# Will this change to a Trainium2 kernel pass its check?

The kernel runs 3 model parts in a row (bitnet, griffin, tinyllama) on the 8 cores of one Trainium2 chip. It is written with Tile and Bass and kept as a source tree under src/, which a build step joins into one file. The check builds it, runs it in the instruction-level simulator with the race detector on, and compares the outputs with a reference. The source before the change passes.

## The change

~~~diff
--- a/src/bitnet/layer.py
+++ b/src/bitnet/layer.py
@@ -77,7 +77,7 @@
     with exchange(k, hidden, 5) as ex:
         rstd = Rstd(k, "b_n2", handover.rows, D, power=1)
         ffn.up(k, ex, hidden, handover.chunks, rstd, w["b_wg"], w["b_wu"], rest)
-    w.window(IN_DOWN, sent="b_hid_mine3")
+    w.window(IN_DOWN, "b_hid_mine3")
     handover = HandOver(k, ("g_x_mine", "g_sq", "g_x", "g_row", "g_rows"), 2)
     with exchange(k, handover.outs) as ex:
         def done(i, y):
@@ -86,7 +86,7 @@
             if i == 1:
                 handover.send_squares(ex)
         y = ffn.down(k, hidden, w["b_wd"], x1, done)
-    w.window(IN_BRANCHES, handover.rows)
+    w.window(IN_BRANCHES, "g_x_mine1")
     return y, handover
 def run(k, after_keys, meanwhile):
     x, gain, table, mask = load(k)
@@ -94,13 +94,13 @@
     after_keys()
     hT, rstd = turned_input(k, x, gain)
     chunks = attention(k, hT, rstd, table, mask)
-    k.stream.window(AFTER_HEAD, sent="b_mix_mine0")
-    k.stream.window(AFTER_MIX, chunks[2][:, 0, :])
+    k.stream.window(AFTER_HEAD, "b_mix_mine0")
+    k.stream.window(AFTER_MIX, "b_mix_mine2")
     xT = embed.turn_own_input(k, *own)
     k.vectors.turn(k)
     handover = HandOver(k, ("b_x1_mine", "b_sq", "b_x1g", "b_row", "b_rows"), 3)
     with exchange(k, handover.outs) as ex:
         x1 = wo.output_projection(k, ex, handover, chunks, k.stream["b_wo"], xT)
-    k.stream.window(IN_UP, handover.rows)
+    k.stream.window(IN_UP, "b_x1_mine2")
     return feed_forward(k, x1, handover, meanwhile)
 
--- a/src/common/stream.py
+++ b/src/common/stream.py
@@ -1,10 +1,7 @@
 from src.common.base import BF, P
-from src.common.exchange import reads_gathered
 RING = 24
 def weight_plan(name, tiles, columns, parts, born, dies):
     return [(f"{name}_{i}", [P, n, columns], BF, born, dies) for i, (_, n) in enumerate(cut(tiles, parts))]
-def landed_plan(windows: dict):
-    return [(f"landed{n}", [1, 8], dtype, 0, 99) for n, dtype in windows.items()]
 def cut(tiles, parts):
     step = -(-tiles // parts)
     return [(first, min(step, tiles - first)) for first in range(0, tiles, step)]
@@ -35,13 +32,11 @@
             self.issue(tile, makers[i](tile))
             weight.tiles.append(tile)
             weight.step = weight.tiles[0].shape[1]
-    def window(self, n, after=None, sent=None):
+    def window(self, n, sent=None):
         if sent is not None:
             tile = self.k.arena.made[sent]
-            self.k.nc.sync.dma_start(out=tile[0:1, 0:8], in_=self.k.zeros[0:1, 0:8])
-        if after is not None:
-            tile = self.k.tile(f"landed{n}")
-            reads_gathered(self.k, self.k.nc.sync.dma_start(out=tile[:], in_=after[0:1, 0:8]))
+            at = (slice(0, 1), *[0] * (len(tile.shape) - 2), slice(0, 8))
+            self.k.nc.sync.dma_start(out=tile[at], in_=self.k.zeros[0:1, 0:8])
         for item in self.windows[n]:
             self.load(item)
     def __getitem__(self, name: str):
--- a/src/griffin/ffn.py
+++ b/src/griffin/ffn.py
@@ -15,32 +15,34 @@
 def activate(r):
     def steps(s, job, ready):
         nc, (a, b, c, mine) = s.k.nc, job.tiles
-        s.wait(nc.vector, *ready)
-        gate = s.signal(nc.vector.tensor_tensor(a[:], job.gate.view, r[:], op=OP.mult), "dve")
-        lift = s.signal(nc.vector.tensor_tensor(c[:], job.lift.view, r[:], op=OP.mult), "dve")
-        s.wait(nc.scalar, gate)
-        gelu = s.signal(nc.scalar.activation(b[:], a[:], AF.Gelu_apprx_tanh), "act")
-        s.wait(nc.vector, gelu, lift)
-        return s.signal(nc.vector.tensor_tensor(mine[:], b[:], c[:], op=OP.mult), "dve")
+        s.wait(nc.scalar, s.signal(nc.vector.tensor_tensor(a[:], job.gate_view, r[:], op=OP.mult), "dve"))
+        s.wait(nc.vector, s.signal(nc.scalar.activation(b[:], a[:], AF.Gelu_apprx_tanh), "act"))
+        scaled = s.signal(nc.vector.tensor_tensor(c[:], b[:], r[:], op=OP.mult), "dve")
+        s.wait(nc.vector, *ready, scaled)
+        return s.signal(nc.vector.tensor_tensor(mine[:], job.lift.view, c[:], op=OP.mult), "dve")
     return steps
 def start_up(k, chunks, rstd, wg, wup):
-    (first, rest), jobs = chunk_sources(chunks), []
-    for i in range(4):
-        bank = k.arena.bank("gu")
-        outputs = [Output(bank[:, n * T : (n + 1) * T], w, HIDDEN_COLUMNS[i], fresh=n == 0) for n, w in enumerate((wg, wup))]
+    first, rest = chunk_sources(chunks)
+    banks = [k.arena.bank("gu") for _ in range(6)]
+    gates = [Output(banks[i // 2][:, i % 2 * T : (i % 2 + 1) * T], wg, HIDDEN_COLUMNS[i], i % 2 == 0) for i in range(4)]
+    lifts = [Output(banks[2 + i][:, 0:T], wup, HIDDEN_COLUMNS[i]) for i in range(4)]
+    for gate in gates:
+        gate.add(k, first, False)
+    gates[0].add(k, rest, True)
+    rstd.totals()
+    for gate in gates[1:]:
+        gate.add(k, rest, True)
+    r = rstd.spread()
+    lifts[0].add(k, first + rest, True)
+    jobs = []
+    for i, (gate, lift) in enumerate(zip(gates, lifts)):
         tiles = [k.tile(name) for name in (*(f"g_h_{n}{i}" for n in "abc"), f"g_hid_mine{i}")]
-        jobs.append(Job(*outputs, first + rest if i > 1 else None, tiles, [bank]))
-    for job in jobs[:2]:
-        for out in (job.gate, job.lift):
-            out.add(k, first, False)
-    rstd.totals()
-    for job in jobs[:2]:
-        for out in (job.gate, job.lift):
-            out.add(k, rest, True)
-    return jobs, rstd.spread()
-def finish_up(k, ex, gathered, chunks, started, wg, wup):
+        jobs.append(Job(None, lift, first + rest if i else None, tiles, [banks[2 + i], *(banks[:2] if i == 3 else [])]))
+        jobs[i].gate_view = gate.view
+    return jobs, r
+def finish_up(k, ex, gathered, chunks, started, wup):
     jobs, r = started
-    run(k, "g_up", jobs, activate(r), [*wg.tiles, *wup.tiles, *chunks, r])
+    run(k, "g_up", jobs, activate(r), [*wup.tiles, *chunks, r])
     for job, chunk in zip(jobs, gathered):
         ex.gather(chunk[:], job.tiles[3][:])
 def down(k, chunks, weights, x1):
--- a/src/griffin/layer.py
+++ b/src/griffin/layer.py
@@ -5,7 +5,7 @@
 from src.common.warm import keep_warm
 from src.griffin import branches, ffn, gates
 from src.griffin.config import D
-from src.windows import IN_DOWN2, IN_GATES, IN_PROJECT, IN_UP2
+from src.windows import IN_DOWN2, IN_GATES, IN_OUT, IN_PROJECT, IN_UP2
 def run(k, y0, handover, rates, conv, between, outs, send_piece, send_next):
     w, x = k.stream, [y0[i][:, 0:256] for i in range(2)]
     gathered = [k.tile(f"g_u{i}") for i in range(2)]
@@ -15,31 +15,32 @@
         own_u, side = branches.branches(k, ex, gathered, handover.chunks, rstd, w["g_wu"], w["g_wy"], conv)
         between()
         send_piece(ex, 0)
-    w.window(IN_GATES, gathered[1][:, 0, :])
+    w.window(IN_GATES, "g_u_mine1")
     gates.load_table(k, 0, AF.Exp)
     keep_warm(k, 3.0)
     z = [k.tile(f"g_z{i}") for i in range(2)]
     with exchange(k, [*z, *outs]) as ex:
         gates.recurrence(k, ex, z, gathered, w["g_wr"], w["g_wi"], own_u, side, rates)
         send_piece(ex, 1)
+    w.window(IN_OUT, "g_z_mine1")
     keep_warm(k, 9.5)
     handover = HandOver(k, ("g_x1_mine", "g_sq1_", "g_x1g", "g_row1", "g_rows1"), 2)
     with exchange(k, [*handover.outs, *outs]) as ex:
         x1 = ffn.output_projection(k, ex, handover, z, w["g_wo"], x)
         send_piece(ex, 2)
         send_piece(ex, 3)
-    w.window(IN_UP2, handover.rows)
+    w.window(IN_UP2, "g_x1_mine1")
     hidden = [k.tile(f"g_hid{i}") for i in range(4)]
     keep_warm(k, 3.5)
     started = ffn.start_up(k, handover.chunks, Rstd(k, "g_n2", handover.rows, D), w["g_wg"], w["g_wup"])
     with exchange(k, hidden) as ex:
-        ffn.finish_up(k, ex, hidden, handover.chunks, started, w["g_wg"], w["g_wup"])
-    w.window(IN_DOWN2, hidden[3][:, 0, :])
+        ffn.finish_up(k, ex, hidden, handover.chunks, started, w["g_wup"])
+    w.window(IN_DOWN2, "g_hid_mine3")
     gathered = k.tile("t_x")
     keep_warm(k, 3.0)
     with exchange(k, [gathered]) as ex:
         y = ffn.down(k, hidden, w["g_wd"], x1)
         send_next(ex, gathered, y)
-    w.window(IN_PROJECT, gathered[:, 0, 0, :])
+    w.window(IN_PROJECT, "t_x_mine")
     return y, gathered
 
--- a/src/schedule.py
+++ b/src/schedule.py
@@ -7,7 +7,7 @@
 from src.common.arena import Arena
 from src.common.kernel import Kernel
 from src.common.outputs import store_on_first
-from src.common.stream import Stream, landed_plan
+from src.common.stream import Stream
 from src.griffin import branches, gates
 from src.griffin import layer as griffin
 from src.griffin import result as out1
@@ -18,8 +18,8 @@
 from src.tinyllama import layer as tinyllama
 from src.tinyllama import weights as tinyllama_weights
 from src.tinyllama.plan import PLAN as TINYLLAMA
-from src.windows import LANDED, WINDOWS
-PLAN = [*consts.PLAN, *warm.PLAN, *landed_plan(LANDED), *vectors.plan(VECTOR_ROWS), *BITNET, *GRIFFIN, *TINYLLAMA]
+from src.windows import WINDOWS
+PLAN = [*consts.PLAN, *warm.PLAN, *vectors.plan(VECTOR_ROWS), *BITNET, *GRIFFIN, *TINYLLAMA]
 LOADS = [*bitnet_weights.LOADS, *griffin_weights.LOADS, *tinyllama_weights.LOADS]
 def layers(k):
     made = {}
--- a/src/windows.py
+++ b/src/windows.py
@@ -1,5 +1,4 @@
-from src.common.base import BF, F32
-(START, AFTER_HEAD, AFTER_MIX, IN_UP, IN_DOWN, IN_BRANCHES, IN_GATES, IN_UP2, IN_DOWN2, IN_PROJECT) = range(10)
+START, AFTER_HEAD, AFTER_MIX, IN_UP, IN_DOWN, IN_BRANCHES, IN_GATES, IN_OUT, IN_UP2, IN_DOWN2, IN_PROJECT = range(11)
 WINDOWS = [
     ["b_wk", "b_wv", "b_wq", "b_wo", "b_wg:3"],
     ["b_wg:2"],
@@ -7,10 +6,10 @@
     ["b_wu:3", "b_wd"],
     ["g_wu"],
     ["g_wy", "g_wr", "g_wi"],
-    ["g_wo", "g_wg:4"],
-    ["g_wup", "g_wd", "t_wq", "t_kp_raw"],
-    ["t_wk", "t_wv"],
+    ["g_wo", "g_wg"],
+    ["g_wup:2"],
+    ["g_wup:2", "g_wd"],
+    ["t_kp_raw", "t_wk", "t_wv", "t_wq"],
     ["t_vp_raw", "t_wo"],
 ]
-LANDED = {n: BF for n in (AFTER_MIX, IN_GATES, IN_DOWN2, IN_PROJECT)} | {n: F32 for n in (IN_UP, IN_BRANCHES, IN_UP2)}
 
~~~

## Review

The diff makes start_up in src/griffin/ffn.py take six banks named "gu" where the old loop took four, and it hands banks to Job objects. Where is "gu" defined, how many banks does it have, and which lines use arena.bank or the Job class?

~~~text
$ grep -rnE '"gu"|\bbank\(|Job\(|class Output|class Job|\.banks|import .*(Job|Output)' src
src/griffin/gates.py:2:from src.common.linear import Output
src/griffin/gates.py:38:    outputs = [Output(k.arena.bank("ri")[:, 0:T], w, c) for w in (wr, wi) for c in OWN_COLUMNS]
src/griffin/ffn.py:2:from src.common.gated import Job, run
src/griffin/ffn.py:3:from src.common.linear import Output, waves
src/griffin/ffn.py:11:    outputs = [Output(k.arena.bank("go")[:, 0:T], weights, OWN_COLUMNS[i]) for i in range(2)]
src/griffin/ffn.py:29:        bank = k.arena.bank("gu")
src/griffin/ffn.py:32:        jobs.append(Job(*outputs, first + rest if i > 1 else None, tiles, [bank]))
src/griffin/ffn.py:50:    outputs = [Output(k.arena.bank("gd")[:, 0:T], weights, OWN_COLUMNS[i]) for i in range(2)]
src/griffin/branches.py:2:from src.common.linear import Output
src/griffin/branches.py:27:    outputs = [Output(k.arena.bank("uy")[:, 0:T], w, OWN_COLUMNS[i]) for w in (wu, wy) for i in range(2)]
src/schedule.py:1:from src.banks import BANKS
src/banks.py:18:    "gu": (3, 4, 5, 6, 7, 0),
src/common/warm.py:9:    ps = k.arena.bank("warm")
src/common/arena.py:27:        self.sbuf, self.psum, self.banks, self.uses, self.made = sbuf, psum, banks, {}, {}
src/common/arena.py:35:    def bank(self, name: str, dtype=F32):
src/common/arena.py:37:        bank = self.banks[name][n % len(self.banks[name])]
src/common/arena.py:41:        return self.bank(name, BF)
src/common/gated.py:2:class Job:
src/common/gated.py:4:        self.gate, self.lift, self.sources, self.tiles, self.banks = gate, lift, sources, tiles, banks
src/common/gated.py:17:            for tile in (*scratch, *job.banks):
src/common/linear.py:2:class Output:
src/common/norms.py:10:    ps = k.arena.bank("spread") if ps is None else ps
src/common/norms.py:19:    ps = k.arena.bank("sq")
src/common/norms.py:24:        ps, n = k.arena.bank("sq"), view.shape[1]
src/common/norms.py:34:        self.bank = k.arena.bank("tot")
src/tinyllama/angles.py:11:    ps = k.arena.bank("tangle")
src/tinyllama/attend.py:23:        ps = k.arena.bank("ts")
src/tinyllama/attend.py:55:    ps = k.arena.bank("tm")
src/tinyllama/wo.py:14:    ps, y, both = k.arena.bank("two"), k.tile("t_y"), k.tile("t_mix_both")
src/tinyllama/qkv.py:17:    nc, squares, ps, out = k.nc, k.tile("t_sq"), k.arena.bank("trs"), k.tile("t_rstd")
src/tinyllama/qkv.py:25:    ps = k.arena.bank(name)[:MINE, 0 : weights.tiles[0].shape[2]]
src/bitnet/ffn.py:5:from src.common.gated import Job, run
src/bitnet/ffn.py:6:from src.common.linear import Output
src/bitnet/ffn.py:40:    job = Job(gate, lift, sources, tiles, banks)
src/bitnet/ffn.py:47:    banks = [k.arena.bank("gu") for _ in range(6)]
src/bitnet/ffn.py:57:    bank = k.arena.bank("rest")
src/bitnet/attend.py:21:        ps = k.arena.bank("s")
src/bitnet/attend.py:53:    ps = k.arena.bank("mix")
src/bitnet/wo.py:4:from src.common.linear import Output
src/bitnet/wo.py:7:    return [Output(k.arena.bank(name)[:, 0:width], weights, c) for c, width in zip(COLUMNS, (T, T, HALF))]
(41 lines in all)
~~~

"gu" is six banks, (3, 4, 5, 6, 7, 0), at src/banks.py line 18, and src/common/gated.py holds Job and run. The changed activate signals and waits, and job.gate becomes None. In src/common/gated.py, how does run use job.gate, sources, banks, and ready?

~~~text
$ cat -n src/common/gated.py | sed -n '1,60p'
1	from src.common.section import Section
2	class Job:
3	    def __init__(self, gate, lift, sources, tiles, banks):
4	        self.gate, self.lift, self.sources, self.tiles, self.banks = gate, lift, sources, tiles, banks
5	def run(k, name, jobs, activate, reads):
6	    with Section(k, name, ("pe", "act", "dve")) as s:
7	        for job in jobs:
8	            ready = []
9	            if job.sources is not None:
10	                if job.gate is not None:
11	                    job.gate.add(k, job.sources, True, in_section=True)
12	                last = job.lift.add(k, job.sources, True, in_section=True)
13	                ready = [s.signal(last, "pe")]
14	            mark = activate(s, job, ready)
15	            *scratch, result = job.tiles
16	            s.finished(result, mark)
17	            for tile in (*scratch, *job.banks):
18	                s.finished(tile)
19	        for tile in reads:
20	            s.finished(tile)
~~~

run in src/common/gated.py adds only job.lift at line 12 when the gate is None, and calls s.finished on the tiles and banks at lines 16 to 20. Section decides how these are ordered with code outside. Which lines of src/common/section.py hold it?

~~~text
$ grep -rnE . src/common/section.py
1:class Section:
2:    def __init__(self, k, name, engines):
3:        self.k, self.name = k, name
4:        self.sems = {e: k.section_semaphore(e) for e in engines}
5:        self.count = dict.fromkeys(engines, 0)
6:        self.tiles = {}
7:    def __enter__(self):
8:        self.done = {}
9:        self.guard = self.k.tc.tile_critical(name=self.name, done=self.done)
10:        self.guard.__enter__()
11:        return self
12:    def signal(self, inst, engine) -> tuple[str, int]:
13:        inst.then_inc(self.sems[engine], 1)
14:        self.count[engine] += 1
15:        return engine, self.count[engine]
16:    def wait(self, on, *marks):
17:        for engine, value in marks:
18:            on.wait_ge(self.sems[engine], value)
19:    def finished(self, tile, *marks):
20:        for mark in marks or [(engine, None) for engine in self.sems]:
21:            self.tiles.setdefault(mark, []).append(tile)
22:    def __exit__(self, *error):
23:        if error[0] is None:
24:            for engine, total in self.count.items():
25:                assert total, f"{self.name}: {engine} never signals"
26:                ends = self.tiles.pop((engine, None), [])
27:                self.tiles.setdefault((engine, total), []).extend(ends)
28:            for (engine, value), tiles in sorted(self.tiles.items()):
29:                self.done[self.sems[engine], value] = [t[:] for t in tiles]
30:        return self.guard.__exit__(*error)
~~~

src/banks.py line 18 gives "gu" as (3, 4, 5, 6, 7, 0). The added six banks in griffin start_up may meet banks of norms or the warm-up. Which bank numbers do the other names in src/banks.py have, in particular those used by spread, tot, sq and warm?

~~~text
$ cat -n src/banks.py | sed -n '1,60p'
1	BANKS = {
2	    "turn": (0, 1, 2, 3, 4, 5, 6),
3	    "kv": (7, 0, 1),
4	    "vt": (2, 3),
5	    "spread": (4,),
6	    "angle": (5, 6),
7	    "q": (3, 0, 7),
8	    "s": (4, 5, 6, 4, 5, 6, 0, 1),
9	    "pT": (2, 3, 4),
10	    "mix": (1, 7, 5),
11	    "own": (4, 5),
12	    "vec": (5,),
13	    "wo": (7, 0, 6),
14	    "down": (3, 4, 5),
15	    "sq": (1, 2),
16	    "tot": (1,),
17	    "rest": (2,),
18	    "gu": (3, 4, 5, 6, 7, 0),
19	    "y": (2, 3, 4),
20	    "uy": (5, 6, 7, 0),
21	    "ri": (1, 2, 3, 4),
22	    "go": (5, 6),
23	    "gd": (7, 0),
24	    "kT": (2, 3, 4),
25	    "tx": (5,),
26	    "tq": (6,),
27	    "tk": (7,),
28	    "tv": (0,),
29	    "trs": (1,),
30	    "qT": (5,),
31	    "ts": (2, 3, 4, 6),
32	    "tp": (7, 0),
33	    "tm": (1,),
34	    "two": (5,),
35	    "tangle": (2,),
36	    "warm": (3, 2, 1, 0, 0, 2, 3, 3),
37	}
~~~

src/banks.py shows "spread" on bank 4 alone at line 5, "tot" on bank 1 at line 16, and "gu" on 3, 4, 5, 6, 7, 0. If griffin's take of "gu" begins at index 0, its gates 2 and 3 lie in bank 4 while rstd.spread() runs. Does Rstd.spread in src/common/norms.py take that bank?

~~~text
$ grep -rnE . src/common/norms.py
1:from src.common.base import F32, OP, P, token_tiles
2:from src.common.exchange import reads_gathered
3:EPS = 1.0e-6
4:def rstd_columns(k, out, sums, width, power=0):
5:    nc, (n, count) = k.nc, out.shape
6:    nc.vector.tensor_scalar(out, sums, 1.0 / width, EPS, op0=OP.mult, op1=OP.add)
7:    nc.gpsimd.tensor_tensor(out, out, k.consts.powers[:n, power, 0:count], op=OP.pow)
8:def spread(k, out, columns, tokens, diagonal, ps=None):
9:    nc, tiles = k.nc, token_tiles(tokens)
10:    ps = k.arena.bank("spread") if ps is None else ps
11:    for t, (t0, n) in enumerate(tiles):
12:        nc.vector.tensor_scalar(diagonal[:n, t0 : t0 + n], k.consts.ident32[:n, :n], columns[:n, t : t + 1], None, op0=OP.mult)
13:    for t, (t0, n) in enumerate(tiles):
14:        nc.tensor.matmul(ps[:, t0 : t0 + n], k.consts.ones32[:n, :], diagonal[:n, t0 : t0 + n], start=True, stop=True)
15:    nc.scalar.copy(out, ps[:, 0:tokens])
16:def squares_row(k, row, squares):
17:    nc, total = k.nc, row.shape[1]
18:    full = [s for s in squares if s[0].shape[1] == total]
19:    ps = k.arena.bank("sq")
20:    for i, (view, weight) in enumerate(full):
21:        nc.tensor.matmul(ps[0:1, 0:total], weight, view, start=i == 0, stop=i == len(full) - 1)
22:    nc.vector.tensor_copy(row[:], ps[0:1, 0:total])
23:    for view, weight in squares[len(full) :]:
24:        ps, n = k.arena.bank("sq"), view.shape[1]
25:        nc.tensor.matmul(ps[0:1, 0:n], weight, view, start=True, stop=True)
26:        at = k.rank_dve.at(k.rank_dve.half * n, n)
27:        nc.vector.tensor_tensor(row[:, at], row[:, at], ps[0:1, 0:n], op=OP.add)
28:class Rstd:
29:    def __init__(self, k, prefix, rows, width, power=0):
30:        self.k, self.prefix, self.rows, self.width, self.power = k, prefix, rows, width, power
31:        self.tokens = rows.shape[1]
32:    def totals(self):
33:        k, tiles = self.k, token_tiles(self.tokens)
34:        self.bank = k.arena.bank("tot")
35:        ps = self.bank[:, 0:8]
36:        for t, (t0, n) in enumerate(tiles):
37:            total = k.nc.tensor.matmul(ps[:n, t : t + 1], self.rows[:, t0 : t0 + n], k.consts.ones8[:], start=True, stop=True)
38:            reads_gathered(k, total)
39:        self.columns = k.tile(self.prefix + "_cols")
40:        for t, (t0, n) in enumerate(tiles):
(55 lines in all)
~~~

Lines 8 to 10 of src/common/norms.py take bank "spread" only if ps is None, and line 34 stores self.bank from "tot", which is bank 1. The printed lines did not show the method Rstd.spread. Do lines 39 to 55 pass self.bank as ps or leave it out?

~~~text
$ cat -n src/common/norms.py | sed -n '39,55p'
39	        self.columns = k.tile(self.prefix + "_cols")
40	        for t, (t0, n) in enumerate(tiles):
41	            if n == P and t + 1 < len(tiles) and tiles[t + 1][1] == P:
42	                continue
43	            first = 0 if n == P else t
44	            rstd_columns(k, self.columns[:n, first : t + 1], ps[:n, first : t + 1], self.width, self.power)
45	    def spread(self):
46	        k = self.k
47	        out = k.tile(self.prefix + "_r")
48	        spread(k, out[:], self.columns, self.tokens, k.tile(self.prefix + "_diag"), self.bank[:, 64 : 64 + self.tokens])
49	        return out
50	def rstd_plan(prefix, tokens, born, dies):
51	    return [
52	        (prefix + "_cols", [P, 3], F32, born, born),
53	        (prefix + "_diag", [P, tokens], F32, born, born),
54	        (prefix + "_r", [P, tokens], F32, born, dies),
55	    ]
~~~

Line 48 of src/common/norms.py passes self.bank, so spread stays on bank 1 and not on bank 4, which "gu" holds. The second hazard is Stream.window, which now writes zeros into g_u_mine1, g_x_mine1, b_x1_mine2, g_x1_mine1, t_x_mine and others. Where are those tiles made, sized, born, and read after the send?

~~~text
$ grep -rnE '_mine|own_u|\bmine\b|\.made|class HandOver|def send_next|def gather' src
src/griffin/gates.py:51:        trail, mine = k.tile(f"g_trail{i}"), k.tile(f"g_z_mine{i}")
src/griffin/gates.py:53:        k.nc.vector.tensor_tensor(mine[:], trail[:], side[i][:], op=OP.mult)
src/griffin/gates.py:54:        ex.gather(gathered[i][:], mine[:])
src/griffin/layer.py:15:        own_u, side = branches.branches(k, ex, gathered, handover.chunks, rstd, w["g_wu"], w["g_wy"], conv)
src/griffin/layer.py:23:        gates.recurrence(k, ex, z, gathered, w["g_wr"], w["g_wi"], own_u, side, rates)
src/griffin/layer.py:26:    handover = HandOver(k, ("g_x1_mine", "g_sq1_", "g_x1g", "g_row1", "g_rows1"), 2)
src/griffin/result.py:5:    mine = k.tile("g_y_mine")
src/griffin/result.py:10:        evacuate(k, mine[:n, t, :].rearrange("t (p i) -> t i p", i=2), ps[:n, 0:OWN].rearrange("t (i p) -> t i p", i=2))
src/griffin/result.py:11:    return mine
src/griffin/result.py:12:def send(k, ex, out, mine):
src/griffin/result.py:13:    k.nc.gpsimd.tensor_copy(out[:, 0], mine[:])
src/griffin/result.py:14:    ex.to_first(out[:], [(lambda r: out[:, r], mine[:])])
src/griffin/plan.py:18:    *[(f"g_x_mine{i}", [P, T], BF, 5, 6) for i in TWO],
src/griffin/plan.py:29:    *[(f"g_u_mine{i}", [P, T], BF, 6, 7) for i in TWO],
src/griffin/plan.py:32:    *[(f"g_z_mine{i}", [P, T], BF, 7, 8) for i in TWO],
src/griffin/plan.py:35:    *[(f"g_x1_mine{i}", [P, T], BF, 8, 9) for i in TWO],
src/griffin/plan.py:42:    *[(f"g_hid_mine{i}", [P, T], BF, 9, 10) for i in FOUR],
src/griffin/plan.py:45:    ("g_y_mine", [P, 2, OWN], BF, 11, 12),
src/griffin/ffn.py:17:        nc, (a, b, c, mine) = s.k.nc, job.tiles
src/griffin/ffn.py:24:        return s.signal(nc.vector.tensor_tensor(mine[:], b[:], c[:], op=OP.mult), "dve")
src/griffin/ffn.py:31:        tiles = [k.tile(name) for name in (*(f"g_h_{n}{i}" for n in "abc"), f"g_hid_mine{i}")]
src/griffin/branches.py:14:def convolve(k, i, wide, total, mine):
src/griffin/branches.py:23:    last(mine)
src/griffin/branches.py:36:        mine = k.tile(f"g_u_mine{i}")
src/griffin/branches.py:38:        own.append(convolve(k, i, wide[i], total, mine))
src/griffin/branches.py:39:        ex.gather(gathered[i][:], mine[:])
src/common/handover.py:4:class HandOver:
src/common/handover.py:7:        self.mine, self.sq, gathered, row, rows = names
src/common/handover.py:15:        send, square = k.tile(f"{self.mine}{i}"), k.tile(f"{self.sq}{i}")
src/common/arena.py:27:        self.sbuf, self.psum, self.banks, self.uses, self.made = sbuf, psum, banks, {}, {}
src/common/arena.py:33:        self.made[name] = tile = self.sbuf.tile(e.shape, e.dtype, name=name, tag=name, offset=e.offset)
src/common/stream.py:40:            tile = self.k.arena.made[sent]
src/common/exchange.py:15:    def gather(self, dst, src, pattern=GATHER, **sizes):
src/tinyllama/plan.py:18:    ("t_x_mine", [P, 4, SEQUENCES], BF, 10, 11),
src/tinyllama/plan.py:32:    ("t_mix_mine", [P, 4, MINE], BF, 12, 12),
src/tinyllama/attend.py:63:    out = k.tile("t_mix_mine")
src/tinyllama/attend.py:80:    mine = mix(k, pT, new, past, v_row)
src/tinyllama/attend.py:81:    ex.gather(gathered[:], mine[:], "R p h b -> S p R h b")
src/tinyllama/qkv.py:6:    mine = k.tile("t_x_mine")
src/tinyllama/qkv.py:9:        k.nc.vector.tensor_scalar(mine[:, i, :], x, k.vectors("tinyllama_g_a", i), None, op0=OP.mult)
(72 lines in all)
~~~

The result placed g_u_mine, g_x_mine, g_x1_mine and g_hid_mine in src/griffin/plan.py with lives such as 6 to 7, showed made in src/common/arena.py and convolve(..., mine) in src/griffin/branches.py; bitnet lines were cut. In src/common/stream.py, how does load treat ":2" items, which queue and tile are used, and what does RING guard?

~~~text
$ cat -n src/common/stream.py | sed -n '1,60p'
1	from src.common.base import BF, P
2	from src.common.exchange import reads_gathered
3	RING = 24
4	def weight_plan(name, tiles, columns, parts, born, dies):
5	    return [(f"{name}_{i}", [P, n, columns], BF, born, dies) for i, (_, n) in enumerate(cut(tiles, parts))]
6	def landed_plan(windows: dict):
7	    return [(f"landed{n}", [1, 8], dtype, 0, 99) for n, dtype in windows.items()]
8	def cut(tiles, parts):
9	    step = -(-tiles // parts)
10	    return [(first, min(step, tiles - first)) for first in range(0, tiles, step)]
11	class Weight:
12	    def __init__(self, tiles, step):
13	        self.tiles, self.step = tiles, step
14	    def __call__(self, tile, columns=slice(None)):
15	        return self.tiles[tile // self.step][:, tile % self.step, columns]
16	class Stream:
17	    def __init__(self, k, loads, windows):
18	        self.k, self.done, self.count = k, {}, 0
19	        self.sems = [k.tc.alloc_semaphore(f"stream{i}") for i in range(RING)]
20	        self.loads, self.windows = dict(loads), windows
21	        assert set(self.loads) == {n.partition(":")[0] for w in windows for n in w}
22	    def issue(self, tile, pairs, reads=()):
23	        k, sem = self.k, self.sems[self.count % RING]
24	        self.count += 1
25	        with k.tc.tile_critical(name=f"load{self.count}", done={(sem, 16 * len(pairs)): [t[:] for t in (tile, *reads)]}):
26	            for out, in_ in pairs:
27	                k.nc.sync.dma_start(out=out, in_=in_).then_inc(sem, 16)
28	    def load(self, item):
29	        name, _, count = item.partition(":")
30	        makers = self.loads[name](self.k)
31	        weight = self.done.setdefault(name, Weight([], 0))
32	        first = len(weight.tiles)
33	        for i in range(first, first + int(count) if count else len(makers)):
34	            tile = self.k.tile(f"{name}_{i}")
35	            self.issue(tile, makers[i](tile))
36	            weight.tiles.append(tile)
37	            weight.step = weight.tiles[0].shape[1]
38	    def window(self, n, after=None, sent=None):
39	        if sent is not None:
40	            tile = self.k.arena.made[sent]
41	            self.k.nc.sync.dma_start(out=tile[0:1, 0:8], in_=self.k.zeros[0:1, 0:8])
42	        if after is not None:
43	            tile = self.k.tile(f"landed{n}")
44	            reads_gathered(self.k, self.k.nc.sync.dma_start(out=tile[:], in_=after[0:1, 0:8]))
45	        for item in self.windows[n]:
46	            self.load(item)
47	    def __getitem__(self, name: str):
48	        return self.done[name]
49	def by_rows(pieces, parts, pattern="(k p) c -> p k c", **sizes):
50	    views = [(at, v.rearrange(pattern, **(sizes or dict(p=P))), v.shape[1]) for at, v in pieces]
51	    def part(first, n):
52	        return lambda tile: [(tile[:, :, at : at + width], v[:, first : first + n, :]) for at, v, width in views]
53	    return [part(first, n) for first, n in cut(views[0][1].shape[1], parts)]
54	def sliced(weight, parts):
55	    return lambda k: by_rows([(0, k.ins[weight][:, :])], parts)
56	def grouped(weight, group, parts):
57	    def load(k):
58	        view = k.ins[weight].rearrange("(r p i) c -> p r (i c)", p=P, i=group)
59	        ranks = view.shape[1]
60	        def part(first, n):
~~~

In src/common/stream.py ":2" loads the next two parts on nc.sync, and load count modulo RING, 24, picks the semaphore. Moving g_wup to two windows before up-projection opens two hazards: planned lives that begin too late, and semaphores shared 24 loads apart. What lives and part counts do the weight_plan and loader lines give?

~~~text
$ grep -rnE 'weight_plan\(|sliced\(|grouped\(|"[bgt]_[kv]p_raw"|"[bgt]_(wup|wg|wu|wd|wy|wq|wk|wv|wo|wr|wi)",|\("[bgt]_w[a-z]+"' src
src/griffin/plan.py:7:    *weight_plan("g_wu", 16, OWN, 2, 2, 6),
src/griffin/plan.py:8:    *weight_plan("g_wy", 16, OWN, 2, 2, 6),
src/griffin/plan.py:9:    *weight_plan("g_wr", 16, OWN, 2, 3, 7),
src/griffin/plan.py:10:    *weight_plan("g_wi", 16, OWN, 2, 3, 7),
src/griffin/plan.py:11:    *weight_plan("g_wo", 16, OWN, 2, 3, 8),
src/griffin/plan.py:12:    *weight_plan("g_wg", 16, OWN_HIDDEN, 4, 4, 9),
src/griffin/plan.py:13:    *weight_plan("g_wup", 16, OWN_HIDDEN, 4, 5, 9),
src/griffin/plan.py:14:    *weight_plan("g_wd", 32, OWN, 4, 5, 10),
src/griffin/weights.py:3:    ("g_wu", grouped("griffin_w_u", 2, 2)),
src/griffin/weights.py:4:    ("g_wy", grouped("griffin_w_y", 2, 2)),
src/griffin/weights.py:5:    ("g_wr", grouped("griffin_w_r", 2, 2)),
src/griffin/weights.py:6:    ("g_wi", grouped("griffin_w_i", 2, 2)),
src/griffin/weights.py:7:    ("g_wo", grouped("griffin_w_o", 2, 2)),
src/griffin/weights.py:8:    ("g_wg", grouped("griffin_w_mgate", 2, 4)),
src/griffin/weights.py:9:    ("g_wup", grouped("griffin_w_mup", 2, 4)),
src/griffin/weights.py:10:    ("g_wd", grouped("griffin_w_mdown", 4, 4)),
src/windows.py:4:    ["b_wk", "b_wv", "b_wq", "b_wo", "b_wg:3"],
src/windows.py:9:    ["g_wy", "g_wr", "g_wi"],
src/windows.py:10:    ["g_wo", "g_wg:4"],
src/windows.py:11:    ["g_wup", "g_wd", "t_wq", "t_kp_raw"],
src/windows.py:12:    ["t_wk", "t_wv"],
src/windows.py:13:    ["t_vp_raw", "t_wo"],
src/common/stream.py:4:def weight_plan(name, tiles, columns, parts, born, dies):
src/common/stream.py:54:def sliced(weight, parts):
src/common/stream.py:56:def grouped(weight, group, parts):
src/tinyllama/layer.py:6:    kT = cache.turn_keys(k, cache.arrange(k, w["t_kp_raw"], "t_kp"))
src/tinyllama/plan.py:5:    *weight_plan("t_wq", 16, 512, 2, 9, 11),
src/tinyllama/plan.py:6:    *weight_plan("t_wk", 16, 64, 1, 9, 11),
src/tinyllama/plan.py:7:    *weight_plan("t_wv", 16, 64, 1, 9, 11),
src/tinyllama/plan.py:8:    *weight_plan("t_wo", 16, OWN, 1, 10, 13),
src/tinyllama/weights.py:11:    ("t_kp_raw", past("tinyllama_k_past")),
src/tinyllama/weights.py:12:    ("t_vp_raw", past("tinyllama_v_past")),
src/tinyllama/weights.py:13:    ("t_wk", grouped("tinyllama_w_k", 2, 1)),
src/tinyllama/weights.py:14:    ("t_wv", grouped("tinyllama_w_v", 2, 1)),
src/tinyllama/weights.py:15:    ("t_wq", grouped("tinyllama_w_q", 2, 2)),
src/tinyllama/weights.py:16:    ("t_wo", sliced("tinyllama_w_o", 1)),
src/tinyllama/attend.py:76:    past = arrange(k, weights["t_vp_raw"], "t_vp")
src/bitnet/plan.py:33:    *weight_plan("b_wq", TILES, OWN, 4, 0, 2),
src/bitnet/plan.py:34:    *weight_plan("b_wo", TILES, OWN, 4, 0, 3),
src/bitnet/weights.py:48:    ("b_wk", pair_head("bitnet_w_k")),
(46 lines in all)
~~~

g_wup is planned from phase 5 and g_wg from 4, in four parts each, so two times ':2' loads it whole inside its planned life. One open hazard is window(IN_GATES, 'g_u_mine1') before gates.recurrence takes own_u: what does convolve in src/griffin/branches.py return, the mine tile that is zeroed, or another one?

~~~text
$ cat -n src/griffin/branches.py | sed -n '12,48p'
12	        v.tensor_scalar(wide[i][:, 0:3], k.vectors("griffin_b_u", i).to_broadcast([P, 3]), -1.0, None, op0=OP.mult)
13	    return total, wide
14	def convolve(k, i, wide, total, mine):
15	    v, acc = k.nc.vector, [k.tile(f"g_conv{i}_{j}") for j in range(4)]
16	    tap = lambda j: k.vectors(f"griffin_taps{j}", i)
17	    v.tensor_scalar(acc[0][:], wide[:, 0:T], tap(0), total[:, i : i + 1], op0=OP.mult, op1=OP.add)
18	    for j in (1, 2):
19	        v.scalar_tensor_tensor(acc[j][:], wide[:, j : j + T], tap(j), acc[j - 1][:], op0=OP.mult, op1=OP.add)
20	    def last(out):
21	        v.scalar_tensor_tensor(out[:], wide[:, 3 : 3 + T], tap(3), acc[2][:], op0=OP.mult, op1=OP.add)
22	        return out
23	    last(mine)
24	    return lambda: last(acc[3])
25	def branches(k, ex, gathered, chunks, rstd, wu, wy, prepared):
26	    nc, (first, rest) = k.nc, chunk_sources(chunks)
27	    outputs = [Output(k.arena.bank("uy")[:, 0:T], w, OWN_COLUMNS[i]) for w in (wu, wy) for i in range(2)]
28	    total, wide = prepared
29	    for out in outputs:
30	        out.add(k, first, False)
31	    rstd.totals()
32	    for out in outputs[:2]:
33	        out.add(k, rest, True)
34	    r, own, side = rstd.spread(), [], []
35	    for i in range(2):
36	        mine = k.tile(f"g_u_mine{i}")
37	        nc.vector.tensor_tensor(wide[i][:, 3 : 3 + T], outputs[i].view, r[:], op=OP.mult)
38	        own.append(convolve(k, i, wide[i], total, mine))
39	        ex.gather(gathered[i][:], mine[:])
40	    own = [make() for make in own]
41	    for i in range(2):
42	        outputs[2 + i].add(k, rest, True)
43	        a = k.tile(f"g_side_in{i}")
44	        nc.vector.tensor_tensor(a[:], outputs[2 + i].view, r[:], op=OP.mult)
45	        side.append(k.tile(f"g_side{i}"))
46	        nc.scalar.activation(side[i][:], a[:], AF.Gelu_apprx_tanh, bias=k.vectors("griffin_b_y", i))
47	    return own, side
~~~

convolve returns a lambda that runs last(acc[3]), and line 40 calls it to build own, so g_u_mine1 is read at line 39 by ex.gather and the zeros miss own_u. Now the zero DMA must wait for the gather's read of its source. In src/common/exchange.py, which queue does gather use, and which semaphore marks the source as sent?

~~~text
$ cat -n src/common/exchange.py | sed -n '1,75p'
1	from contextlib import contextmanager
2	from concourse.replica_groups import get_cc_xor_peer_info
3	from concourse import mybir
4	from src.common.base import GROUP, RANKS
5	GATHER = "R p c -> S p R c"
6	GATHER_TOKENS = "R p t c -> S p t R c"
7	GATHER_ROWS = "R p c -> S (R p) c"
8	SENDS = "sends"
9	class Exchange:
10	    def __init__(self, k, cc):
11	        self.k, self.cc, self.used = k, cc, 0
12	    def _next(self):
13	        self.used += 1
14	        return self.cc.sems[self.used - 1]
15	    def gather(self, dst, src, pattern=GATHER, **sizes):
16	        sem = self._next()
17	        inc = self.cc.remote_dma_broadcast_einops(dst, src, remote_sem=sem, repeat=pattern, sizes=sizes or None)
18	        self.k.tc.add_to_no_dep_group(SENDS, self.cc.last_trigger.ins)
19	        self.cc.wait_inc(sem, inc, acquire=[dst])
20	    def to_first(self, whole, pairs):
21	        sem, pool = self._next(), [mybir.EngineType.Pool]
22	        for arm in self.k.tc.SwitchCoreId(pool):
23	            rank = arm.logical % RANKS
24	            if rank:
25	                to = get_cc_xor_peer_info(arm.logical, rank, node_id_4=arm.node_id_4)
26	                for slot, source in pairs:
27	                    self.cc.remote_dma(
28	                        slot(rank),
29	                        source,
30	                        remote_sem=sem,
31	                        pid=to.peer_pid,
32	                        routing_id=to.peer_routing_id,
33	                        dma_engine_mask=to.peer_dma_mask,
34	                    )
35	            else:
36	                self.cc.wait_entry_barrier(synchronizes=[whole])
37	                peers = (get_cc_xor_peer_info(arm.logical + r, r, node_id_4=arm.node_id_4) for r in range(1, RANKS))
38	                engines = sum(bin(peer.peer_dma_mask).count("1") for peer in peers)
39	                self.cc.wait_inc(sem, engines * len(pairs), acquire=[whole])
40	def reads_gathered(k, inst):
41	    k.tc.declare_no_dep(inst.ins, group=SENDS, reason="the arrivals cover the data")
42	    return inst
43	@contextmanager
44	def exchange(k, outs, gathers=None, stream=None):
45	    with k.tc.collective(replica_groups=GROUP, shared_outs=[o[:] for o in outs], sems=gathers or len(outs), stream=stream) as cc:
46	        yield Exchange(k, cc)
~~~

gather calls remote_dma_broadcast_einops, puts its trigger in the SENDS group and marks arrivals with sem; those lines did not show the queue or a local source semaphore. Gates 0 and 1 share one bank by the slices that the diff takes of it, and gate 1 is built with fresh false. Does src/common/linear.py clear the bank once only, and how does add order its matmuls?

~~~text
$ grep -rnE . src/common/linear.py
1:from src.common.exchange import reads_gathered
2:class Output:
3:    def __init__(self, view, weights, columns, fresh=True):
4:        self.view, self.weights, self.columns, self.started = view, weights, columns, not fresh
5:        self.shared = view.shape[-1] * 2 <= 512
6:    def add(self, k, sources, last, in_section=False):
7:        for n, (tile, moving) in enumerate(sources):
8:            stop = last and n == len(sources) - 1
9:            weights = self.weights(tile, self.columns)[: moving.shape[0]]
10:            inst = k.nc.tensor.matmul(self.view, weights, moving, start=not self.started, stop=stop, skip_group_check=self.shared)
11:            if not in_section:
12:                reads_gathered(k, inst)
13:            self.started = True
14:        return inst
15:def project(k, view, weights, columns, sources):
16:    Output(view, weights, columns).add(k, sources, True)
17:def waves(k, outputs, chunks, early, done):
18:    for sources in chunks[:early]:
19:        for out in outputs:
20:            out.add(k, sources, False)
21:    rest = [s for sources in chunks[early:] for s in sources]
22:    for i, out in enumerate(outputs):
23:        out.add(k, rest, True)
24:        done(i)
~~~

src/common/linear.py line 10 sets start only while started is False, so gate 0's first matmul carries start and gate 1's matmuls do not; lines 11 and 12 exempt outside matmuls from the SENDS group. The queue and source semaphore of the sends, and the uses of bitnet's zeroed tiles, stayed unread. Does the changed kernel pass the check?

## Verdict

1. The change makes griffin start_up take six "gu" banks with all gates and lift 0 outside the section, moves weight loads between windows, and paces windows by zero writes into sent tiles instead of arrivals.
2. Banks: "gu" is 3, 4, 5, 6, 7, 0 (src/banks.py line 18). "tot" is bank 1, and Rstd.spread reuses it (src/common/norms.py lines 34, 48), so "spread" on bank 4 is not taken. Closed.
3. Shared gate banks: gates 0 and 2 start theirs, gates 1 and 3 are not fresh, and the diff adds them in that order (src/common/linear.py lines 4, 10). Closed.
4. Section: src/common/gated.py lines 9 to 18 skip a None gate, signal "pe" for each of lifts 1 to 3, and release banks at section totals; job 3 releases both gate banks after their last reads. Entry waits for gates and lift 0 rest on tile_critical, unread; likely held.
5. Weights: g_wg lives 4 to 9 and g_wup 5 to 9, four parts each (src/griffin/plan.py lines 12, 13). Two loads of two parts precede start_up. Likely closed; the 24-semaphore ring was not fully counted.
6. Zero writes: own_u is acc[3], not g_u_mine1 (src/griffin/branches.py lines 23, 24, 40). Waiting for each send to finish reading is the heaviest risk: it rests on library code and HandOver, both unread, so it stays open. It likely holds, because these writes carry no exemption from SENDS.

Forecast: passes.

## The check

~~~text
tile_stack_bitnet_griffin_tinyllama.py: 50 modules, 1788 lines
Relative error of output 0 in the simulator: 5.014e-03
Relative error of output 1 in the simulator: 6.483e-03
Relative error of output 2 in the simulator: 6.557e-03
1 passed
~~~

## What the pass rests on

The check passed, with relative errors of 5.014e-03, 6.483e-03 and 6.557e-03. Of the changed lines, activate in src/griffin/ffn.py delays the wait on ready until just before the lift is read. Do the lines of src/griffin/ffn.py as now changed give the vector engine any other ordering after the tensor engine's lift matmuls?

~~~text
$ cat -n src/griffin/ffn.py | sed -n '1,58p'
1	from src.common.base import AF, OP
2	from src.common.gated import Job, run
3	from src.common.linear import Output, waves
4	from src.griffin.config import HIDDEN_COLUMNS, OWN_COLUMNS, T, chunk_sources
5	def output_projection(k, ex, handover, chunks, weights, x):
6	    x1 = []
7	    def done(i):
8	        x1.append(k.tile(f"g_x1_{i}"))
9	        k.nc.vector.scalar_tensor_tensor(x1[i][:], outputs[i].view, k.vectors("griffin_b_o", i), x[i], op0=OP.add, op1=OP.add)
10	        handover.send(ex, i, x1[i][:], k.vectors("griffin_g_m", i), k.consts.ones[:])
11	    outputs = [Output(k.arena.bank("go")[:, 0:T], weights, OWN_COLUMNS[i]) for i in range(2)]
12	    waves(k, outputs, chunk_sources(chunks), 1, done)
13	    handover.send_squares(ex)
14	    return x1
15	def activate(r):
16	    def steps(s, job, ready):
17	        nc, (a, b, c, mine) = s.k.nc, job.tiles
18	        s.wait(nc.scalar, s.signal(nc.vector.tensor_tensor(a[:], job.gate_view, r[:], op=OP.mult), "dve"))
19	        s.wait(nc.vector, s.signal(nc.scalar.activation(b[:], a[:], AF.Gelu_apprx_tanh), "act"))
20	        scaled = s.signal(nc.vector.tensor_tensor(c[:], b[:], r[:], op=OP.mult), "dve")
21	        s.wait(nc.vector, *ready, scaled)
22	        return s.signal(nc.vector.tensor_tensor(mine[:], job.lift.view, c[:], op=OP.mult), "dve")
23	    return steps
24	def start_up(k, chunks, rstd, wg, wup):
25	    first, rest = chunk_sources(chunks)
26	    banks = [k.arena.bank("gu") for _ in range(6)]
27	    gates = [Output(banks[i // 2][:, i % 2 * T : (i % 2 + 1) * T], wg, HIDDEN_COLUMNS[i], i % 2 == 0) for i in range(4)]
28	    lifts = [Output(banks[2 + i][:, 0:T], wup, HIDDEN_COLUMNS[i]) for i in range(4)]
29	    for gate in gates:
30	        gate.add(k, first, False)
31	    gates[0].add(k, rest, True)
32	    rstd.totals()
33	    for gate in gates[1:]:
34	        gate.add(k, rest, True)
35	    r = rstd.spread()
36	    lifts[0].add(k, first + rest, True)
37	    jobs = []
38	    for i, (gate, lift) in enumerate(zip(gates, lifts)):
39	        tiles = [k.tile(name) for name in (*(f"g_h_{n}{i}" for n in "abc"), f"g_hid_mine{i}")]
40	        jobs.append(Job(None, lift, first + rest if i else None, tiles, [banks[2 + i], *(banks[:2] if i == 3 else [])]))
41	        jobs[i].gate_view = gate.view
42	    return jobs, r
43	def finish_up(k, ex, gathered, chunks, started, wup):
44	    jobs, r = started
45	    run(k, "g_up", jobs, activate(r), [*wup.tiles, *chunks, r])
46	    for job, chunk in zip(jobs, gathered):
47	        ex.gather(chunk[:], job.tiles[3][:])
48	def down(k, chunks, weights, x1):
49	    y = k.tile("g_y")
50	    def finish(i):
51	        k.nc.vector.tensor_tensor(y[:, i, :], outputs[i].view, x1[i][:], op=OP.add)
52	    outputs = [Output(k.arena.bank("gd")[:, 0:T], weights, OWN_COLUMNS[i]) for i in range(2)]
53	    waves(k, outputs, chunk_sources(chunks), 3, finish)
54	    return y
~~~

Lines 21 and 22 of src/griffin/ffn.py answer the question: ready is the one printed mark from the lift matmuls that line 21 waits for, and scaled covers DVE and ACT work alone. With ready taken out and scaled kept, is the read of job.lift.view at line 22 left unordered with the matmuls of lifts 1 to 3?

One order that the change relies on is the wait for ready at line 21 of src/griffin/ffn.py. Lifts 1 to 3 are added inside the section (src/common/gated.py lines 9 to 13), and ready holds the "pe" mark of the last matmul. The vector engine reads that PSUM bank at line 22. The mark scaled follows the gate, which was computed before the section, so it says nothing of the lift. Without ready the vector engine can read a bank the tensor engine is still accumulating into, and the race detector should report it.

~~~diff
--- a/src/griffin/ffn.py
+++ b/src/griffin/ffn.py
@@ -18,7 +18,7 @@
         s.wait(nc.scalar, s.signal(nc.vector.tensor_tensor(a[:], job.gate_view, r[:], op=OP.mult), "dve"))
         s.wait(nc.vector, s.signal(nc.scalar.activation(b[:], a[:], AF.Gelu_apprx_tanh), "act"))
         scaled = s.signal(nc.vector.tensor_tensor(c[:], b[:], r[:], op=OP.mult), "dve")
-        s.wait(nc.vector, *ready, scaled)
+        s.wait(nc.vector, scaled)
         return s.signal(nc.vector.tensor_tensor(mine[:], job.lift.view, c[:], op=OP.mult), "dve")
     return steps
 def start_up(k, chunks, rstd, wg, wup):
~~~

The build should pass and the simulator should stop with a data race, RaceCondition, between a PE matmul into a lift bank and the DVE multiply at line 22 of src/griffin/ffn.py, likely for job 1.

~~~text
tile_stack_bitnet_griffin_tinyllama.py: 50 modules, 1788 lines
E   concourse.bass_interp.WorkerRaceCondition: Worker process crashed during simulation: 1 (exit code 1), 2 (exit code 1), 3 (exit code 1), 4 (exit code 1), 5 (exit code 1), 6 (exit code 1), 7 (exit code 1), 8 (exit code 1)
E   Worker 1 raised bass_rust.PsumBankConflict: PSUM bank conflict (core 0): DVE READ(gu_9_4190) and the earlier PE WRITE(gu_9_4190) both use PSUM bank 6, partitions 0-31, and nothing orders them: the earlier instruction is PE instruction #1709 and engine DVE is only synchronized with PE instructions through #1693. Two engines may not access one 2048-byte PSUM bank within the same 32-partition quadrant at the same time, reads included and whether or not their bytes overlap (here partitions 0-127 on PE and 0-127 on DVE): the bank is one single-ported RAM per partition and the hardware does not arbitrate. On trn2 the NEFF runs to completion and NRT reports TRAINIUM_NC_ERROR_TYPE_PSUM_COLLISION (NRT_EXEC_COMPLETED_WITH_ERR, code 1004), a colliding read can return corrupted data and a colliding Activation or DVE write is mostly dropped; measured for every pairing of a PE write, an Activation read or write and a DVE read or write in one block, clean across quadrants and across banks. Order the two with a semaphore wait, or put them on different banks. (neuron-cc's scheduler fences such pa
E   Prior Instruction I-4328 :  PE Matmult out=[dt.float32@gu_9_4190_set:[[512, 128], [1, 256]]] in=[dt.bfloat16@g_x1g1_2921_set+1792:[[2048, 128], [1, 256]], dt.bfloat16@g_wup_3_4144_set+1537:[[2048, 128], [4, 128]]] start_tensor_calc=False stop_tensor_calc=True tile_size=(128, 128) tile_position=(0, 0)  update:S[section_pe0]++1 layer=timed_kernel
E   Current Instruction I-4335 : DVE TensorTensor wait:S[section_dve0]>=5 out=[dt.bfloat16@g_hid_mine1_4293_set:[[256, 128], [1, 256]]] in=[dt.float32@gu_9_4190_set:[[512, 128], [1, 256]], dt.float32@g_h_c1_4292_set:[[256, 128], [1, 256]]] op=AluOpType.mult  update:S[section_dve0]++1 layer=timed_kernel
E   Prior WRITE AP: PhysicalAccessPattern(ap=[[512, 128], [1, 256]], offset=0, dtype=dt.float32, dynamic_ap_info=None, memref='gu_9_4190', memsetref='gu_9_4190_set', shape_register=None, bass_ap=None)
E   Current READ AP: PhysicalAccessPattern(ap=[[512, 128], [1, 256]], offset=0, dtype=dt.float32, dynamic_ap_info=None, memref='gu_9_4190', memsetref='gu_9_4190_set', shape_register=None, bass_ap=None)
E   Prior Instruction Traceback:
E     File "test_sim_stack_bitnet_griffin_tinyllama.py", line 1161, in test_tile_stack_bitnet_griffin_tinyllama
E       _rtest()
E     File "test_sim_stack_bitnet_griffin_tinyllama.py", line 867, in test_tile_stack_bitnet_griffin_tinyllama
E       _ret = tile_stack_bitnet_griffin_tinyllama_kernel(tc, ins, outs)
E     File "src/main.py:5, in tile_stack_bitnet_griffin_tinyllama_kernel
E       schedule__run(tc, ins, outs)
E     File "src/schedule.py:49, in schedule__run
E       schedule__layers(k)
E     File "src/schedule.py:39, in schedule__layers
E       y1, x3 = griffin_layer__run(k, y0, handover, made["rates"], made["conv"], while_u_travels, all0, send0, send_x3)
E     File "src/griffin/layer.py:37, in griffin_layer__run
E       griffin_ffn__finish_up(k, ex, hidden, handover.chunks, started, w["g_wup"])
E     File "src/griffin/ffn.py:45, in griffin_ffn__finish_up
E       common_gated__run(k, "g_up", jobs, griffin_ffn__activate(r), [*wup.tiles, *chunks, r])
E     File "src/common/gated.py:12, in common_gated__run
E       last = job.lift.add(k, job.sources, True, in_section=True)
E     File "src/common/linear.py:10, in add
E       inst = k.nc.tensor.matmul(self.view, weights, moving, start=not self.started, stop=stop, skip_group_check=self.shared)
E   Current Instruction Traceback:
E     File "test_sim_stack_bitnet_griffin_tinyllama.py", line 1161, in test_tile_stack_bitnet_griffin_tinyllama
E       _rtest()
E     File "test_sim_stack_bitnet_griffin_tinyllama.py", line 867, in test_tile_stack_bitnet_griffin_tinyllama
E       _ret = tile_stack_bitnet_griffin_tinyllama_kernel(tc, ins, outs)
E     File "src/main.py:5, in tile_stack_bitnet_griffin_tinyllama_kernel
E       schedule__run(tc, ins, outs)
E     File "src/schedule.py:49, in schedule__run
E       schedule__layers(k)
E     File "src/schedule.py:39, in schedule__layers
E       y1, x3 = griffin_layer__run(k, y0, handover, made["rates"], made["conv"], while_u_travels, all0, send0, send_x3)
E     File "src/griffin/layer.py:37, in griffin_layer__run
E       griffin_ffn__finish_up(k, ex, hidden, handover.chunks, started, w["g_wup"])
E     File "src/griffin/ffn.py:45, in griffin_ffn__finish_up
E       common_gated__run(k, "g_up", jobs, griffin_ffn__activate(r), [*wup.tiles, *chunks, r])
...
E       mark = activate(s, job, ready)
E     File "src/griffin/ffn.py:22, in steps
E       return s.signal(nc.vector.tensor_tensor(mine[:], job.lift.view, c[:], op=common_base__OP.mult), "dve")
E   (The other workers' errors are in this exception's `raised`, and on stderr.)
1 failed
~~~

## Why

Lifts 1 to 3 are accumulated inside the section (src/common/gated.py lines 9 to 13). For these jobs line 21 of src/griffin/ffn.py makes the vector engine wait for ready, the "pe" mark that src/common/gated.py line 13 takes from the last lift matmul, before line 22 reads the lift. The changed kernel passed. With ready removed, the DVE multiply writing g_hid_mine1 waited for section_dve0>=5 and conflicted in PSUM bank 6 with PE matmul #1709 into gu_9_4190, DVE being synchronized with PE only through #1693. The runs do not isolate the six-bank layout, the zero writes or the moved weight loads.

In these runs, the multiply reading a lift accumulated inside the section held with a wait on that lift's last matmul before it, and failed for job 1 without that wait.

Read before the verdict: src/common/gated.py:1-60, src/banks.py:1-60, src/common/norms.py:39-55, src/common/stream.py:1-60, src/griffin/branches.py:12-48, src/common/exchange.py:1-75.
